# Will this change to a Trainium2 kernel pass its check?

The kernel runs 3 model parts in a row (gemma1b, dsv2, olmo1) on the 8 cores of one Trainium2 chip. It is written with Tile and Bass and kept as a source tree under src/, which a build step joins into one file. The check builds it, runs it in the instruction-level simulator with the race detector on, and compares the outputs with a reference. The source before the change passes.

## The change

~~~diff
--- a/src/common/arena.py
+++ b/src/common/arena.py
@@ -1,7 +1,7 @@
 from types import SimpleNamespace
 from concourse import mybir
 BF16, F32 = mybir.dt.bfloat16, mybir.dt.float32
-CONST, WORK, WEIGHT, END = 0, 8192, 62272, 212800
+CONST, WORK, WEIGHT, END = 0, 7936, 62016, 212800
 class Arena:
     def __init__(self, nc, stack):
         self.nc = nc
--- a/src/common/setup.py
+++ b/src/common/setup.py
@@ -4,7 +4,7 @@
 from src.common.consts import ALU, EPS, FAR, GAINS, LATER, ROWS
 from src.common import tables
 I32 = mybir.dt.int32
-AT = WEIGHT + 136320
+AT = WEIGHT + 138496
 TEMPS = {
     "grow": (AT, [128, 128], BF16),
     "key1": (AT + 256, [128, 8, 48], I32),
--- a/src/dsv2/ffn.py
+++ b/src/dsv2/ffn.py
@@ -3,14 +3,15 @@
 from src.dsv2.config import FIRST, HIDDEN_ROWS, OWN, TILES
 TILES_ROWS = list(enumerate(HIDDEN_ROWS))
 def prepare(env, m):
-    env.nc.gpsimd.memset(m.gu[:, 16 * 1368 :], 0.0)
+    for t in (m.gate, m.up):
+        env.nc.gpsimd.memset(t[:, 16 * 684 :], 0.0)
 def prepare_lower(env, m):
     env.nc.gpsimd.memset(m.down[:, 5, :], 0.0)
 def _lift(nc, s, m, banks, tiles, hid, a, z, tick=None):
     return ffn.lift(
         nc, s, banks, tiles, TILES,
-        lambda i, k: m.gu[:, 1368 * k + 128 * i : 1368 * k + 128 * i + 128],
-        lambda i, k: m.gu[:, 1368 * k + 684 + 128 * i : 1368 * k + 684 + 128 * i + 128],
+        lambda i, k: m.gate[:, 684 * k + 128 * i : 684 * k + 128 * i + 128],
+        lambda i, k: m.up[:, 684 * k + 128 * i : 684 * k + 128 * i + 128],
         lambda k: m.hall2[:, :, k, a:z],
         ACT.Silu, lambda i: m.act[:, i, :], lambda i: hid[: HIDDEN_ROWS[i], i, :], 8 * (z - a), tick,
     )
@@ -23,7 +24,7 @@
     )
 def first(env, m):
     nc, b = env.nc, env.banks
-    with env.lanes.section("dsv2.ffn", [m.hall2, m.gu, m.down, m.act, m.hida, m.hidb, m.parta, *b[:7]]) as s:
+    with env.lanes.section("dsv2.ffn", [m.hall2, m.gate, m.up, m.down, m.act, m.hida, m.hidb, m.parta, *b[:7]]) as s:
         nc.gpsimd.memset(m.hida[:, 5, :], 0.0)
         clear = s.pool.up(nc.gpsimd.memset(m.hidb[:, 5, :], 0.0))
         nc.vector.wait_ge(s.pool.sem, clear)
@@ -32,7 +33,7 @@
         _lower(nc, s, m, b[3:7], range(TILES), m.hida, m.parta, ready, 8 * FIRST)
 def lift_piece(env, m, first, last):
     nc, b = env.nc, env.banks
-    with env.lanes.section("dsv2.lift", [m.hall2, m.gu, m.act, m.hidb, *b[5 : 5 + min(3, last - first)]]) as s:
+    with env.lanes.section("dsv2.lift", [m.hall2, m.gate, m.up, m.act, m.hidb, *b[5 : 5 + min(3, last - first)]]) as s:
         _lift(nc, s, m, b[5:8], TILES_ROWS[first:last], m.hidb, FIRST, OWN)
 def lower_piece(env, m, first, last):
     nc, b = env.nc, env.banks
--- a/src/dsv2/layer.py
+++ b/src/dsv2/layer.py
@@ -11,8 +11,8 @@
         q = m.wq[:].rearrange("p k (h e) -> p k h e", h=2)[:, :, :, 128:192]
         s.pool.up(nc.gpsimd.tensor_copy(m.wqr[:].rearrange("p k (h e) -> p k h e", h=2), q))
 def lift_loads(env, m):
-    both = m.gu[:, : 16 * 1368].rearrange("p (k n) -> p k n", k=16)
-    return [[(m.gu, rows(env, "w_gate"), both[:, :, 0:684]), (m.gu, rows(env, "w_up"), both[:, :, 684:1368])]]
+    body = lambda t: t[:, : 16 * 684].rearrange("p (k n) -> p k n", k=16)
+    return [[(m.gate, rows(env, "w_gate"), body(m.gate))], columns(m.up, rows(env, "w_up"), 2, body(m.up))]
 def lower_loads(env, m):
     down = env.ins["dsv2_w_down"]
     body = down[:640, :].rearrange("(k p) n -> p k n", p=128)
--- a/src/dsv2/plan.py
+++ b/src/dsv2/plan.py
@@ -1,14 +1,15 @@
 from src.common.arena import BF16, F32, WEIGHT as W, WORK as A
 TABLE = {
-    "wkv": (W + 93312, [128, 16, 576], BF16),
-    "wq": (W + 111744, [128, 16, 384], BF16),
-    "lift": (W + 124032, [128, 4, 512], BF16),
-    "wo": (W + 128128, [128, 2, 2048], BF16),
-    "gu": (W, [128, 21984], BF16),
-    "down": (W + 43968, [128, 6, 2048], BF16),
-    "wqr": (W + 144512, [128, 16, 128], BF16),
+    "wkv": (W + 69312, [128, 16, 576], BF16),
+    "wq": (W + 87744, [128, 16, 384], BF16),
+    "wqr": (W + 100032, [128, 16, 128], BF16),
+    "lift": (W + 104128, [128, 4, 512], BF16),
+    "wo": (W + 108224, [128, 2, 2048], BF16),
+    "gate": (W + 116416, [128, 11040], BF16),
+    "up": (W, [128, 11040], BF16),
+    "down": (W + 22080, [128, 6, 2048], BF16),
     "wkr": (A + 25152, [128, 16, 128], BF16),
-    "hall": (W + 136320, [128, 8, 16, 32], BF16),
+    "hall": (W + 138496, [128, 8, 16, 32], BF16),
     "xg": (A + 13280, [128, 16, 32], F32),
     "sq": (A + 15328, [128, 16, 32], BF16),
     "lv": (A + 13280, [128, 4, 256], BF16),
@@ -25,11 +26,11 @@
     "kr": (A + 35040, [128, 2, 256], BF16),
     "v": (A + 36064, [128, 2, 256], BF16),
     "t": (A + 47008, [128, 2, 256], F32),
-    "sm": (W + 144512, [128, 4, 256], F32),
+    "sm": (W + 146688, [128, 4, 256], F32),
     "st": (A + 53888, [128, 16], F32),
-    "p": (W + 136320, [128, 4, 256], F32),
-    "pn": (W + 140416, [128, 4, 256], BF16),
-    "pt": (W + 142464, [128, 2, 2, 256], BF16),
+    "p": (W + 138496, [128, 4, 256], F32),
+    "pn": (W + 142592, [128, 4, 256], BF16),
+    "pt": (W + 144640, [128, 2, 2, 256], BF16),
     "part": (A + 37088, [128, 8, 16, 32], BF16),
     "sums": (A + 22848, [128, 8, 16, 32], BF16),
     "x1": (A + 32480, [128, 16, 32], F32),
--- a/src/gemma1b/plan.py
+++ b/src/gemma1b/plan.py
@@ -4,9 +4,9 @@
     "wv": (W + 4608, [128, 9, 256], BF16),
     "wq": (W + 9216, [128, 9, 256], BF16),
     "wo": (W + 13824, [128, 2, 1152], BF16),
-    "gate": (W + 46080, [128, 9, 864], BF16),
-    "up": (W + 61632, [128, 9, 864], BF16),
-    "down": (W + 77184, [128, 7, 1152], BF16),
+    "gate": (W + 22080, [128, 9, 864], BF16),
+    "up": (W + 37632, [128, 9, 864], BF16),
+    "down": (W + 53184, [128, 7, 1152], BF16),
     "xo": (A, [128, 1152], BF16),
     "xt": (A + 2304, [128, 9, 48], F32),
     "sq": (A + 4032, [128, 9, 48], BF16),
@@ -39,9 +39,9 @@
     "hall": (A + 32800, [128, 8, 9, 48], BF16),
     "act": (A, [128, 3, 256], F32),
     "hida": (A + 3072, [128, 7, 256], BF16),
-    "hidb": (A + 39712, [128, 7, 128], BF16),
+    "hidb": (A + 52096, [128, 7, 128], BF16),
     "parta": (A + 6912, [128, 8, 9, 32], BF16),
-    "partb": (A + 41504, [128, 8, 9, 16], BF16),
+    "partb": (A, [128, 8, 9, 16], BF16),
     "sumsa": (A + 20544, [128, 8, 9, 32], BF16),
     "sumsb": (A + 49792, [128, 8, 9, 16], BF16),
     "fold": (A + 11520, [128, 9, 32], F32),
--- a/src/olmo1/layer.py
+++ b/src/olmo1/layer.py
@@ -1,10 +1,11 @@
 def loads(env, m):
     rows = lambda name: env.ins["olmo1_" + name].rearrange("(k p) n -> p k n", p=128)
     cache = lambda name: env.ins["olmo1_" + name].rearrange("b h s e -> s (b h) e")
+    wo = rows("w_o")
     return [[load] for load in (
         (m.k, cache("k_past")),
         (m.wq, rows("w_q")), (m.wk, rows("w_k")), (m.wv, rows("w_v")),
         (m.v, cache("v_past")),
-        (m.wo, rows("w_o")),
+        (m.wo0, wo[:, 0:8, :]), (m.wo1, wo[:, 8:16, :]),
     )]
 
--- a/src/olmo1/output.py
+++ b/src/olmo1/output.py
@@ -3,10 +3,10 @@
 from src.olmo1.config import SEQS
 def project(env, m):
     nc, lanes, c, b = env.nc, env.lanes, env.c, env.banks
-    with lanes.section("olmo.project", [m.mixall, m.wo, m.y, b[6]]) as s:
+    with lanes.section("olmo.project", [m.mixall, m.wo0, m.wo1, m.y, b[6]]) as s:
         for r in range(8):
             for h in range(2):
-                last = nc.tensor.matmul(b[6][:SEQS, :256], m.mixall[:, r, h, :], m.wo[:, 2 * r + h, :], start=r + h == 0, stop=r + h == 8)
+                last = nc.tensor.matmul(b[6][:SEQS, :256], m.mixall[:, r, h, :], (m.wo0, m.wo1)[r // 4][:, 2 * (r % 4) + h, :], start=r + h == 0, stop=r + h == 8)
         full = s.pe.up(last)
         nc.vector.wait_ge(s.pe.sem, full)
         s.dve.up(nc.vector.tensor_copy(m.y[:SEQS, :], b[6][:SEQS, :256]))
--- a/src/olmo1/plan.py
+++ b/src/olmo1/plan.py
@@ -1,11 +1,12 @@
 from src.common.arena import BF16, F32, WEIGHT as W, WORK as A
 TABLE = {
-    "k": (W + 68544, [128, 96, 128], BF16),
-    "v": (W + 93120, [128, 96, 128], BF16),
-    "wq": (W + 117696, [128, 16, 256], BF16),
-    "wk": (W + 125888, [128, 16, 256], BF16),
-    "wv": (W + 134080, [128, 16, 256], BF16),
-    "wo": (W + 142272, [128, 16, 256], BF16),
+    "k": (W + 71232, [128, 96, 128], BF16),
+    "v": (W + 46656, [128, 96, 128], BF16),
+    "wq": (W + 95808, [128, 16, 256], BF16),
+    "wk": (W + 104000, [128, 16, 256], BF16),
+    "wv": (W + 138496, [128, 16, 256], BF16),
+    "wo0": (W + 112192, [128, 8, 256], BF16),
+    "wo1": (W + 146688, [128, 8, 256], BF16),
     "mean": (A + 11520, [128, 6], F32),
     "cen": (A + 11552, [128, 16, 6], F32),
     "cg": (A + 11936, [128, 16, 6], F32),
--- a/src/schedule.py
+++ b/src/schedule.py
@@ -42,27 +42,12 @@
     t = setup.place(nc, env.arena)
     with tc.manual_schedule():
         gemma_attention(env, g, t)
-        g_ffn.lift(env, g)
-        env.stream.gate()
-        env.stream.run(g_layer.lower_loads(env, g))
-        more = d_layer.attention_loads(env, d)
-        env.stream.run(more[:3])
-        g_ffn.lower(env, g)
-        d_ffn.prepare(env, d)
-        dsv2_attention(env, d, g, more[3:])
-        with Round(tc, [d.sums[:], d.hall2[:]]) as r:
-            r.scatter(0, d.part[:])
-            g_fold.run(env, g, second=True)
-            d_attn_out.run(env, d)
-            env.stream.gate()
-            env.stream.run(d_layer.lower_loads(env, d)[1:])
-            r.gather(1, d.h[:])
-            env.stream.run(o_layer.loads(env, o)[:1])
-            o_cache.run(env, o)
-        store0 = g_output.run(env, g, outs[0])
+        more = gemma_ffn(env, g, d)
+        dsv2_attention(env, d, g, more)
+        store0 = dsv2_out(env, d, g, o, outs)
         d_ffn.first(env, d)
         env.stream.gate()
-        env.stream.run(o_layer.loads(env, o)[1:])
+        env.stream.run(o_layer.loads(env, o)[2:])
         y1, store1 = tail(env, d, o, outs)
         o_output.clear(env, o)
         on_rank0(tc, lambda: (store0(), o_output.residual(env, o, y1), store1()))
@@ -70,34 +55,42 @@
 def gemma_attention(env, g, t):
     nc, tc = env.nc, env.tc
     setup.load_first(nc, env.ins, env.c, t)
-    setup.load_rest(nc, env.ins, env.c, t)
     pid = nc.sync.partition_id()
     g_entry.load(nc, env.ins, g, pid)
     setup.load_own(nc, env.ins, env.c, t, pid)
     env.stream.run(g_layer.attention_loads(env, g))
     nc.scalar.preload_act_table_set(LOG_EXP)
-    setup.fill_first(nc, env.lanes, env.arena, env.c, t)
-    g_entry.run(env, g)
     with Round(tc, [g.hq[:], g.kvall[:], g.ysums[:], g.hall[:]]) as r:
+        setup.fill_first(nc, env.lanes, env.arena, env.c, t)
+        g_entry.run(env, g)
         r.scatter(0, g.hmine[:])
         g_keys.run(env, g)
         r.gather(1, g.kvo[:])
+        setup.load_rest(nc, env.ins, env.c, t)
+        setup.mask(nc, env.lanes, env.c, t)
         g_queries.run(env, g)
-        setup.mask(nc, env.lanes, env.c, t)
+        env.stream.gate()
+        env.stream.run(g_layer.lift_loads(env, g))
         g_scores.run(env, g)
-        env.stream.gate()
-        more = g_layer.lift_loads(env, g)
-        env.stream.run(more[:2])
         g_mix.run(env, g)
         r.scatter(2, g.yhead[:])
         g_attn_out.run(env, g)
         env.stream.gate()
-        env.stream.run(more[2:])
+        env.stream.run(g_layer.lower_loads(env, g))
         r.gather(3, g.h2[:])
         setup.fill_rest(nc, env.lanes, env.arena, env.c, t)
+def gemma_ffn(env, g, d):
+    g_ffn.lift(env, g)
+    env.stream.gate()
+    env.stream.run(d_layer.attention_loads(env, d))
+    d_ffn.prepare(env, d)
+    first, *more = d_layer.lift_loads(env, d)
+    env.stream.batch(*first)
+    g_ffn.lower(env, g)
+    return more
 def dsv2_attention(env, d, g, more):
     nc, tc = env.nc, env.tc
-    with Round(tc, [g.sumsa[:], d.hall[:], d.latall[:], g.sumsb[:]]) as r:
+    with Round(tc, [g.sumsa[:], d.hall[:], d.latall[:]]) as r:
         r.scatter(0, g.parta[:])
         d_layer.pack(env, d)
         nc.scalar.preload_act_table_set(GELU)
@@ -113,16 +106,26 @@
         nc.scalar.preload_act_table_set(GELU)
         g_ffn.lift_piece(env, g, 4, 7)
         nc.scalar.preload_act_table_set(LOG_EXP)
-        g_ffn.lower_piece(env, g, 0, 9)
-        r.scatter(3, g.partb[:])
         d_queries.run(env, d)
         env.stream.gate()
-        env.stream.run(d_layer.lift_loads(env, d))
         d_ffn.prepare_lower(env, d)
-        env.stream.run(d_layer.lower_loads(env, d)[:1])
+        env.stream.run(d_layer.lower_loads(env, d))
         d_keys.run(env, d)
     d_scores.run(env, d)
     d_mix.run(env, d)
+def dsv2_out(env, d, g, o, outs):
+    with Round(env.tc, [d.sums[:], d.hall2[:], g.sumsb[:]]) as r:
+        r.scatter(0, d.part[:])
+        env.stream.run(o_layer.loads(env, o)[:1])
+        g_ffn.lower_piece(env, g, 0, 9)
+        r.scatter(2, g.partb[:])
+        d_attn_out.run(env, d)
+        env.stream.gate()
+        env.stream.run(o_layer.loads(env, o)[1:2])
+        r.gather(1, d.h[:])
+        o_cache.run(env, o, 0, 48)
+        g_fold.run(env, g, second=True)
+    return g_output.run(env, g, outs[0])
 def tail(env, d, o, outs):
     nc, tc = env.nc, env.tc
     with Round(tc, [d.sumsa[:], o.hall[:], o.mixall[:], d.sumsb[:]]) as r:
@@ -137,13 +140,13 @@
         d_ffn.lift_piece(env, d, 2, 6)
         nc.scalar.preload_act_table_set(LOG_EXP)
         o_token.run(env, o)
-        d_ffn.lower_piece(env, d, 0, 4)
+        o_cache.run(env, o, 48, 96)
+        d_ffn.lower_piece(env, d, 0, 16)
+        r.scatter(3, d.partb[:])
         o_scores.run(env, o)
         o_mix.run(env, o)
         r.gather(2, o.mix[:])
-        d_ffn.lower_piece(env, d, 4, 16)
-        r.scatter(3, d.partb[:])
+        d_fold.run(env, d, second=True)
         o_output.project(env, o)
-        d_fold.run(env, d, second=True)
     return d_output.run(env, d, outs[1])
 
~~~

## Review

The change moves WORK and WEIGHT, reorders loads and splits tiles. Which files does src/ hold?

~~~text
$ wc -l src/*
    1 src/NAME
  206 src/build.py
   22 src/common/arena.py
   38 src/common/consts.py
   11 src/common/env.py
   42 src/common/exchange.py
   46 src/common/ffn.py
   32 src/common/heads.py
   17 src/common/leave.py
   17 src/common/norms.py
   37 src/common/order.py
  115 src/common/setup.py
   14 src/common/softmax.py
   28 src/common/stream.py
   19 src/common/tables.py
   25 src/dsv2/attn_out.py
    7 src/dsv2/config.py
   18 src/dsv2/entry.py
   40 src/dsv2/ffn.py
   13 src/dsv2/fold.py
   33 src/dsv2/keys.py
   25 src/dsv2/latent.py
   20 src/dsv2/layer.py
   19 src/dsv2/mix.py
   11 src/dsv2/output.py
   46 src/dsv2/plan.py
   26 src/dsv2/queries.py
   21 src/dsv2/scores.py
   41 src/gemma1b/attn_out.py
    8 src/gemma1b/config.py
   31 src/gemma1b/entry.py
   38 src/gemma1b/ffn.py
   26 src/gemma1b/fold.py
   25 src/gemma1b/keys.py
   15 src/gemma1b/layer.py
   18 src/gemma1b/mix.py
   11 src/gemma1b/output.py
   50 src/gemma1b/plan.py
   19 src/gemma1b/queries.py
   40 src/gemma1b/scores.py
   17 src/main.py
   22 src/olmo1/cache.py
    8 src/olmo1/config.py
   24 src/olmo1/entry.py
    9 src/olmo1/layer.py
   13 src/olmo1/mix.py
   26 src/olmo1/output.py
   34 src/olmo1/plan.py
   41 src/olmo1/scores.py
   31 src/olmo1/token.py
  148 src/schedule.py
 1644 total
~~~

How do lines 80 to 148 of src/schedule.py order the phases before the change?

~~~text
$ cat -n src/schedule.py | sed -n '80,148p'
80	    g_entry.run(env, g)
81	    with Round(tc, [g.hq[:], g.kvall[:], g.ysums[:], g.hall[:]]) as r:
82	        r.scatter(0, g.hmine[:])
83	        g_keys.run(env, g)
84	        r.gather(1, g.kvo[:])
85	        g_queries.run(env, g)
86	        setup.mask(nc, env.lanes, env.c, t)
87	        g_scores.run(env, g)
88	        env.stream.gate()
89	        more = g_layer.lift_loads(env, g)
90	        env.stream.run(more[:2])
91	        g_mix.run(env, g)
92	        r.scatter(2, g.yhead[:])
93	        g_attn_out.run(env, g)
94	        env.stream.gate()
95	        env.stream.run(more[2:])
96	        r.gather(3, g.h2[:])
97	        setup.fill_rest(nc, env.lanes, env.arena, env.c, t)
98	def dsv2_attention(env, d, g, more):
99	    nc, tc = env.nc, env.tc
100	    with Round(tc, [g.sumsa[:], d.hall[:], d.latall[:], g.sumsb[:]]) as r:
101	        r.scatter(0, g.parta[:])
102	        d_layer.pack(env, d)
103	        nc.scalar.preload_act_table_set(GELU)
104	        g_ffn.lift_piece(env, g, 0, 4)
105	        nc.scalar.preload_act_table_set(LOG_EXP)
106	        g_fold.run(env, g, second=False)
107	        env.stream.gate()
108	        env.stream.run(more)
109	        d_entry.run(env, d)
110	        r.gather(1, d.h[:])
111	        d_latent.run(env, d)
112	        r.gather(2, d.lat[:])
113	        nc.scalar.preload_act_table_set(GELU)
114	        g_ffn.lift_piece(env, g, 4, 7)
115	        nc.scalar.preload_act_table_set(LOG_EXP)
116	        g_ffn.lower_piece(env, g, 0, 9)
117	        r.scatter(3, g.partb[:])
118	        d_queries.run(env, d)
119	        env.stream.gate()
120	        env.stream.run(d_layer.lift_loads(env, d))
121	        d_ffn.prepare_lower(env, d)
122	        env.stream.run(d_layer.lower_loads(env, d)[:1])
123	        d_keys.run(env, d)
124	    d_scores.run(env, d)
125	    d_mix.run(env, d)
126	def tail(env, d, o, outs):
127	    nc, tc = env.nc, env.tc
128	    with Round(tc, [d.sumsa[:], o.hall[:], o.mixall[:], d.sumsb[:]]) as r:
129	        r.scatter(0, d.parta[:])
130	        nc.scalar.preload_act_table_set(SILU)
131	        d_ffn.lift_piece(env, d, 0, 2)
132	        nc.scalar.preload_act_table_set(LOG_EXP)
133	        d_fold.run(env, d, second=False)
134	        o_entry.run(env, o, d.y1t)
135	        r.gather(1, o.h[:])
136	        nc.scalar.preload_act_table_set(SILU)
137	        d_ffn.lift_piece(env, d, 2, 6)
138	        nc.scalar.preload_act_table_set(LOG_EXP)
139	        o_token.run(env, o)
140	        d_ffn.lower_piece(env, d, 0, 4)
141	        o_scores.run(env, o)
142	        o_mix.run(env, o)
143	        r.gather(2, o.mix[:])
144	        d_ffn.lower_piece(env, d, 4, 16)
145	        r.scatter(3, d.partb[:])
146	        o_output.project(env, o)
147	        d_fold.run(env, d, second=True)
148	    return d_output.run(env, d, outs[1])
~~~

Lines 80 to 148 show one Round per phase, with indices passed in rising order. The changed dsv2_out passes 0, 2, 1. How does src/common/exchange.py count and wait by index?

~~~text
$ cat -n src/common/exchange.py | sed -n '1,42p'
1	from concourse import mybir
2	from concourse.libnrt import get_dma_mask_from_physical, logical_to_physical_core_id, PhysicalAddress
3	CHIP = [list(range(8))]
4	class Round:
5	    def __init__(self, tc, into):
6	        self.tc, self.into = tc, into
7	    def __enter__(self):
8	        self.ctx = self.tc.collective(replica_groups=CHIP, shared_outs=self.into, sems=len(self.into))
9	        self.cc = self.ctx.__enter__()
10	        return self
11	    def __exit__(self, *exc):
12	        return self.ctx.__exit__(*exc)
13	    def _send(self, i, mine, **how):
14	        count = self.cc.remote_dma_broadcast_einops(self.into[i], mine, remote_sem=self.cc.sems[i], **how)
15	        self.cc.wait_inc(self.cc.sems[i], count, acquire=[self.into[i]])
16	    def gather(self, i, mine, pattern="R p n t -> S p R n t"):
17	        self._send(i, mine, repeat=pattern)
18	    def scatter(self, i, mine, pattern="R p S n t -> S p R n t"):
19	        self._send(i, mine, rearrange=pattern)
20	def _route(arm, rank):
21	    phys = logical_to_physical_core_id(arm.logical - arm.logical % 8 + rank, arm.node_id_4)
22	    to = PhysicalAddress.from_phys(phys, node_id=arm.node_id_4)
23	    return to.pnc, to.rid, get_dma_mask_from_physical(int(arm) % 128, phys)
24	def to_rank0(tc, every, mine):
25	    nc = tc.nc
26	    nc.sync.dma_start(every[0], mine)
27	    with tc.collective(replica_groups=CHIP, shared_outs=[every[:]], sems=1, stream="rows") as cc:
28	        (arrived,) = cc.sems
29	        for arm in tc.SwitchCoreId(engines=[mybir.EngineType.Pool], n=128):
30	            rank = arm.logical % 8
31	            if rank:
32	                pid, rid, mask = _route(arm, 0)
33	                cc.remote_dma(every[rank], mine, remote_sem=arrived, pid=pid, routing_id=rid, dma_engine_mask=mask)
34	            else:
35	                cc.wait_entry_barrier(synchronizes=[every[:]])
36	                phys = [logical_to_physical_core_id(arm.logical + r, arm.node_id_4) for r in range(8)]
37	                total = sum(get_dma_mask_from_physical(p, phys[0]).bit_count() for p in phys[1:])
38	                cc.wait_inc(arrived, total, acquire=[every[:]])
39	def on_rank0(tc, body):
40	    for arm in tc.SwitchCoreId(engines=[mybir.EngineType.SP], n=128):
41	        if arm.logical % 8 == 0:
42	            body()
~~~

What do gate, run and batch in src/common/stream.py wait on and which queues do they use, since the change moves many of them?

~~~text
$ cat -n src/common/stream.py | sed -n '1,28p'
1	class Stream:
2	    DEPTH = 8
3	    def __init__(self, tc):
4	        self.tc, self.turn = tc, 0
5	        self.sems = [tc.alloc_semaphore(f"stream{i}") for i in range(self.DEPTH)]
6	        self.pace, self.ticks, self.need = tc.alloc_semaphore("pace"), 0, 0
7	    def tick(self):
8	        self.tc.nc.tensor.nop().then_inc(self.pace, 1)
9	        self.ticks += 1
10	    def gate(self):
11	        self.need = self.ticks
12	    def batch(self, *loads):
13	        sem = self.sems[self.turn % self.DEPTH]
14	        tensors = list({id(load[0]): load[0] for load in loads}.values())
15	        with self.tc.tile_critical(name=f"load{self.turn}", done={(sem, 16 * len(loads)): [t[:] for t in tensors]}):
16	            if self.need:
17	                self.tc.nc.sync.wait_ge(self.pace, self.need)
18	                self.need = 0
19	            for tensor, source, *dst in loads:
20	                self.tc.nc.sync.dma_start(dst[0] if dst else tensor[:], source).then_inc(sem, 16)
21	        self.turn += 1
22	    def run(self, batches):
23	        for loads in batches:
24	            self.batch(*loads)
25	def columns(tensor, source, count, dst=None):
26	    dst = tensor[:] if dst is None else dst
27	    step = source.shape[2] // count
28	    return [(tensor, source[:, :, at : at + step], dst[:, :, at : at + step]) for at in range(0, source.shape[2], step)]
~~~

How does src/common/order.py build sections around the tiles that it lists?

~~~text
$ cat -n src/common/order.py | sed -n '1,37p'
1	ENGINES = ("pe", "act", "dve", "pool")
2	class Line:
3	    def __init__(self, sem):
4	        self.sem, self.n = sem, 0
5	    def up(self, ins):
6	        ins.then_inc(self.sem, 1)
7	        self.n += 1
8	        return self.n
9	class Section:
10	    def __init__(self, tc, name, sems, uses):
11	        self.tc, self.name, self.uses, self.done = tc, name, list(uses), {}
12	        self.lines = {e: Line(sems[e]) for e in ENGINES}
13	        self.early = set()
14	    def __enter__(self):
15	        self.pe, self.act, self.dve, self.pool = (self.lines[e] for e in ENGINES)
16	        self.ctx = self.tc.tile_critical(name=self.name, done=self.done)
17	        self.ctx.__enter__()
18	        return self
19	    def free(self, line, count, *tensors):
20	        self.done.setdefault((line.sem, count), []).extend(t[:] for t in tensors)
21	        self.early |= {id(t) for t in tensors}
22	    def __exit__(self, *exc):
23	        if exc[0] is None:
24	            last = [t[:] for t in self.uses if id(t) not in self.early]
25	            for line in self.lines.values():
26	                if line.n:
27	                    self.done.setdefault((line.sem, line.n), []).extend(last)
28	        return self.ctx.__exit__(*exc)
29	class Lanes:
30	    RING = 4
31	    def __init__(self, tc):
32	        self.tc, self.turn = tc, 0
33	        self.sets = [{e: tc.alloc_semaphore(f"lane_{e}{i}") for e in ENGINES} for i in range(self.RING)]
34	    def section(self, name, uses):
35	        sems = self.sets[self.turn % self.RING]
36	        self.turn += 1
37	        return Section(self.tc, name, sems, uses)
~~~

Exchange.py counts per index; stream.py gates a load batch on the tensor pace; order.py frees only listed tiles. The room for constants below WORK shrinks by 256 bytes. Which gemma tiles lie where?

~~~text
$ cat -n src/gemma1b/plan.py | sed -n '1,50p'
1	from src.common.arena import BF16, F32, WEIGHT as W, WORK as A
2	TABLE = {
3	    "wk": (W, [128, 9, 256], BF16),
4	    "wv": (W + 4608, [128, 9, 256], BF16),
5	    "wq": (W + 9216, [128, 9, 256], BF16),
6	    "wo": (W + 13824, [128, 2, 1152], BF16),
7	    "gate": (W + 46080, [128, 9, 864], BF16),
8	    "up": (W + 61632, [128, 9, 864], BF16),
9	    "down": (W + 77184, [128, 7, 1152], BF16),
10	    "xo": (A, [128, 1152], BF16),
11	    "xt": (A + 2304, [128, 9, 48], F32),
12	    "sq": (A + 4032, [128, 9, 48], BF16),
13	    "xg": (A + 4896, [128, 9, 48], F32),
14	    "rs": (A + 49600, [128, 48], F32),
15	    "kprod": (A + 6624, [128, 4, 48], F32),
16	    "ksq": (A + 7392, [128, 2, 48], BF16),
17	    "krs": (A + 7584, [128, 48], F32),
18	    "kvo": (A + 7776, [128, 4, 48], BF16),
19	    "kvall": (A + 8160, [128, 8, 4, 48], BF16),
20	    "hmine": (A + 11232, [128, 8, 9, 24], BF16),
21	    "hq": (A + 39712, [128, 8, 9, 24], BF16),
22	    "vt": (A + 47008, [128, 2, 384], BF16),
23	    "v": (A + 43168, [128, 3, 256], BF16),
24	    "qprod": (A + 15168, [128, 4, 192], F32),
25	    "qsq": (A + 18240, [128, 2, 192], BF16),
26	    "qrs": (A + 19008, [128, 192], F32),
27	    "qt": (A + 19776, [128, 2, 192], BF16),
28	    "sm": (A + 20544, [128, 2, 384], F32),
29	    "p": (A + 23616, [128, 2, 384], F32),
30	    "pn": (A + 26688, [128, 2, 384], BF16),
31	    "pt": (A + 28224, [128, 3, 192], BF16),
32	    "st": (A + 29376, [128, 16], F32),
33	    "mix": (A + 29440, [128, 2, 192], BF16),
34	    "yhead": (A + 15168, [128, 8, 9, 24], BF16),
35	    "ysums": (A + 49792, [128, 8, 9, 24], BF16),
36	    "t": (A + 30208, [128, 9, 48], F32),
37	    "h2": (A + 31936, [128, 9, 48], BF16),
38	    "x1": (A + 45280, [128, 9, 48], F32),
39	    "hall": (A + 32800, [128, 8, 9, 48], BF16),
40	    "act": (A, [128, 3, 256], F32),
41	    "hida": (A + 3072, [128, 7, 256], BF16),
42	    "hidb": (A + 39712, [128, 7, 128], BF16),
43	    "parta": (A + 6912, [128, 8, 9, 32], BF16),
44	    "partb": (A + 41504, [128, 8, 9, 16], BF16),
45	    "sumsa": (A + 20544, [128, 8, 9, 32], BF16),
46	    "sumsb": (A + 49792, [128, 8, 9, 16], BF16),
47	    "fold": (A + 11520, [128, 9, 32], F32),
48	    "fsq": (A + 12672, [128, 9, 32], BF16),
49	    "nat": (A + 47008, [128, 1152], BF16),
50	}
~~~

Where do the dsv2 tiles lie in the WORK region and which of them share bytes with the moved gemma hidb and partb?

~~~text
$ cat -n src/dsv2/plan.py | sed -n '1,46p'
1	from src.common.arena import BF16, F32, WEIGHT as W, WORK as A
2	TABLE = {
3	    "wkv": (W + 93312, [128, 16, 576], BF16),
4	    "wq": (W + 111744, [128, 16, 384], BF16),
5	    "lift": (W + 124032, [128, 4, 512], BF16),
6	    "wo": (W + 128128, [128, 2, 2048], BF16),
7	    "gu": (W, [128, 21984], BF16),
8	    "down": (W + 43968, [128, 6, 2048], BF16),
9	    "wqr": (W + 144512, [128, 16, 128], BF16),
10	    "wkr": (A + 25152, [128, 16, 128], BF16),
11	    "hall": (W + 136320, [128, 8, 16, 32], BF16),
12	    "xg": (A + 13280, [128, 16, 32], F32),
13	    "sq": (A + 15328, [128, 16, 32], BF16),
14	    "lv": (A + 13280, [128, 4, 256], BF16),
15	    "h": (A + 16352, [128, 16, 32], BF16),
16	    "rs": (A + 17376, [128, 32], F32),
17	    "lat": (A + 17504, [128, 5, 32], BF16),
18	    "latg": (A + 17824, [128, 4, 32], F32),
19	    "lsq": (A + 18336, [128, 4, 32], BF16),
20	    "lrs": (A + 18592, [128, 32], F32),
21	    "mix": (A + 18720, [128, 2, 256], BF16),
22	    "latall": (A + 29920, [128, 8, 5, 32], BF16),
23	    "q": (A + 32480, [128, 3, 256], BF16),
24	    "kn": (A + 34016, [128, 2, 256], BF16),
25	    "kr": (A + 35040, [128, 2, 256], BF16),
26	    "v": (A + 36064, [128, 2, 256], BF16),
27	    "t": (A + 47008, [128, 2, 256], F32),
28	    "sm": (W + 144512, [128, 4, 256], F32),
29	    "st": (A + 53888, [128, 16], F32),
30	    "p": (W + 136320, [128, 4, 256], F32),
31	    "pn": (W + 140416, [128, 4, 256], BF16),
32	    "pt": (W + 142464, [128, 2, 2, 256], BF16),
33	    "part": (A + 37088, [128, 8, 16, 32], BF16),
34	    "sums": (A + 22848, [128, 8, 16, 32], BF16),
35	    "x1": (A + 32480, [128, 16, 32], F32),
36	    "hall2": (A + 3328, [128, 8, 16, 32], BF16),
37	    "act": (A + 34560, [128, 3, 208], F32),
38	    "hida": (A + 19744, [128, 6, 48], BF16),
39	    "hidb": (A + 20736, [128, 6, 208], BF16),
40	    "parta": (A + 23232, [128, 8, 16, 6], BF16),
41	    "sumsa": (A + 24768, [128, 8, 16, 6], BF16),
42	    "partb": (A + 37920, [128, 8, 16, 26], BF16),
43	    "sumsb": (A + 44576, [128, 8, 16, 26], BF16),
44	    "y1t": (A + 51232, [128, 16, 32], BF16),
45	    "nat": (A + 26304, [128, 2048], BF16),
46	}
~~~

Where do the olmo tiles lie in the WORK region, since o_cache now runs in two pieces?

~~~text
$ cat -n src/olmo1/plan.py | sed -n '1,34p'
1	from src.common.arena import BF16, F32, WEIGHT as W, WORK as A
2	TABLE = {
3	    "k": (W + 68544, [128, 96, 128], BF16),
4	    "v": (W + 93120, [128, 96, 128], BF16),
5	    "wq": (W + 117696, [128, 16, 256], BF16),
6	    "wk": (W + 125888, [128, 16, 256], BF16),
7	    "wv": (W + 134080, [128, 16, 256], BF16),
8	    "wo": (W + 142272, [128, 16, 256], BF16),
9	    "mean": (A + 11520, [128, 6], F32),
10	    "cen": (A + 11552, [128, 16, 6], F32),
11	    "cg": (A + 11936, [128, 16, 6], F32),
12	    "sq": (A + 12320, [128, 16, 6], BF16),
13	    "rs": (A + 12512, [128, 8], F32),
14	    "h": (A + 12544, [128, 16, 6], BF16),
15	    "hall": (A + 13280, [128, 8, 16, 6], BF16),
16	    "qk": (A + 14816, [128, 192], BF16),
17	    "turned": (A + 15200, [128, 192], F32),
18	    "qr": (A + 15968, [128, 192], BF16),
19	    "vt": (A + 16352, [128, 96], F32),
20	    "prod": (A + 16736, [128, 96], F32),
21	    "s": (A + 17120, [128, 96], F32),
22	    "st": (A + 17504, [128, 16], F32),
23	    "p": (A + 17568, [128, 128], F32),
24	    "pn": (A + 18080, [128, 128], BF16),
25	    "pt": (A + 18336, [128, 96], BF16),
26	    "new": (A + 18528, [128, 128], F32),
27	    "t": (A + 19040, [128, 96], F32),
28	    "mix": (A + 19424, [128, 2, 48], BF16),
29	    "mixall": (A + 52256, [128, 8, 2, 48], BF16),
30	    "y": (A + 11520, [128, 256], BF16),
31	    "x": (A + 30400, [128, 2048], BF16),
32	    "yall": (A + 3328, [128, 8, 256], BF16),
33	    "out": (A + 7424, [128, 2048], BF16),
34	}
~~~

How large are the constants placed below WORK, since WORK falls from 8192 to 7936?

~~~text
$ cat -n src/common/consts.py | sed -n '1,38p'
1	import math
2	from concourse import mybir
3	from src.common.arena import BF16, CONST, F32
4	ALU, ACT = mybir.AluOpType, mybir.ActivationFunctionType
5	FAR = -1e30
6	D1, D2 = math.sqrt(1152.0), math.sqrt(2048.0)
7	GAINS = {
8	    "gemma1b_g_a": (0, 9, 1.0, D1), "gemma1b_g_a2": (9, 9, 1.0, D1), "gemma1b_g_m": (18, 9, 1.0, D1), "gemma1b_g_m2": (27, 9, 1.0, D1),
9	    "gemma1b_g_kn": (36, 2, 0.0, 16.0), "gemma1b_g_qn": (38, 2, 0.0, 1.0),
10	    "dsv2_g_a": (40, 16, 0.0, D2), "dsv2_g_m": (56, 16, 0.0, D2), "dsv2_g_c": (72, 4, 0.0, math.sqrt(512.0)), "olmo1_g_a": (76, 16, 0.0, D2),
11	}
12	LATER = 40
13	ROWS = 94
14	TABLE = {
15	    "ident": (CONST, [128, 128], BF16),
16	    "ones": (CONST + 256, [128, 128], BF16),
17	    "ident32": (CONST + 512, [128, 128], F32),
18	    "turn32": (CONST + 1024, [128, 128], BF16),
19	    "turn64": (CONST + 1280, [128, 128], BF16),
20	    "gain": (CONST + 1536, [128, ROWS], F32),
21	    "mask1": (CONST + 1920, [128, 2, 384], BF16),
22	    "mask2": (CONST + 3456, [128, 2, 256], BF16),
23	    "cos2": (CONST + 4480, [128, 256], BF16),
24	    "sin2": (CONST + 4992, [128, 256], BF16),
25	    "pos": (CONST + 5504, [128, 6], F32),
26	    "eps": (CONST + 7424, [128, 4], F32),
27	    "ones32": (CONST + 7456, [128, 1], F32),
28	    "cos1": (CONST + 5536, [128, 48], BF16),
29	    "sin1": (CONST + 5632, [128, 48], BF16),
30	    "cosq": (CONST + 5728, [128, 192], BF16),
31	    "sinq": (CONST + 6112, [128, 192], BF16),
32	    "y0t": (CONST + 6528, [128, 9, 48], BF16),
33	}
34	EPS = [1152 * 1e-6, 256 * 1e-6, 2048 * 1e-6, 512 * 1e-6]
35	LOG_EXP, GELU, SILU = "natural_log_exp_and_others", "gelu_apprx_tanh_and_others", "silu_and_others"
36	def gain(c, name):
37	    first, rows, _, _ = GAINS[name]
38	    return c.gain[:, first : first + rows]
~~~

The plans give W ends: d.up 22080, d.down 46656, g.down 69312, d.wo 116416, d.gate 138496, d.sm 150784, equal to END minus WEIGHT; constants end at 7460. Which tiles does dsv2 attn_out touch?

~~~text
$ cat -n src/dsv2/attn_out.py | sed -n '1,25p'
1	from src.common import ffn, norms
2	from src.common.consts import ALU, SILU, gain
3	from src.dsv2.config import GEMMA_TILES as G, OWN, TILES
4	def run(env, m):
5	    nc, lanes, c, b = env.nc, env.lanes, env.c, env.banks
6	    uses = [m.sums, m.x1, m.sq, m.xg, m.rs, m.h, c.y0t, c.ident, c.ones, c.gain, c.eps, b[6], b[7]]
7	    with lanes.section("dsv2.attn_out", uses) as s:
8	        pe, act, dve = s.pe, s.act, s.dve
9	        full = ffn.fold(nc, pe, c.ident, b[7], lambda r: m.sums[:, r, :, :], TILES * OWN, env.stream.tick)
10	        y = b[7][:, : TILES * OWN].rearrange("p (n t) -> p n t", n=TILES)
11	        x = c.y0t[:, :, :OWN]
12	        nc.vector.wait_ge(pe.sem, full)
13	        dve.up(nc.vector.tensor_tensor(m.x1[:, :G, :], x, y[:, :G, :], ALU.add))
14	        x1 = dve.up(nc.vector.tensor_tensor(m.x1[:, G:, :], x[:, : TILES - G, :], y[:, G:, :], ALU.add))
15	        nc.scalar.wait_ge(dve.sem, x1)
16	        sq = act.up(norms.squares(nc, m.sq[:], m.x1[:]))
17	        nc.vector.wait_ge(dve.sem, x1)
18	        xg = dve.up(nc.vector.tensor_tensor(m.xg[:], m.x1[:], norms.over_tokens(gain(c, "dsv2_g_m"), OWN), ALU.mult))
19	        nc.tensor.wait_ge(act.sem, sq)
20	        total = pe.up(norms.total(nc, c.ones, b[6][:, :OWN], lambda k: m.sq[:, k, :], TILES))
21	        root = norms.root(nc, s, m.rs[:], b[6][:, :OWN], c.eps[:, 2:3], (pe, total))
22	        nc.scalar.preload_act_table_set(SILU)
23	        nc.vector.wait_ge(act.sem, root)
24	        nc.vector.wait_ge(dve.sem, xg)
25	        dve.up(nc.vector.tensor_tensor(m.h[:], m.xg[:], norms.over_tiles(m.rs[:], TILES), ALU.mult))
~~~

dsv2.attn_out reads c.y0t before the second gemma fold has run in the changed order. Which columns of y0t does the second gemma fold write?

~~~text
$ cat -n src/gemma1b/fold.py | sed -n '1,26p'
1	from src.common import ffn, norms
2	from src.common.consts import ALU, gain
3	from src.gemma1b.config import FIRST, OWN, TILES
4	def run(env, m, second):
5	    nc, lanes, c, b = env.nc, env.lanes, env.c, env.banks
6	    a, z = (FIRST, OWN) if second else (0, FIRST)
7	    t = z - a
8	    sums = m.sumsb if second else m.sumsa
9	    uses = [sums, m.fold, m.fsq, m.rs, m.x1, c.y0t, c.ident, c.ones, c.gain, c.eps, b[7], b[6]]
10	    with lanes.section("gemma.fold", uses) as s:
11	        pe, act, dve = s.pe, s.act, s.dve
12	        full = ffn.fold(nc, pe, c.ident, b[7], lambda r: sums[:, r, :, :], TILES * t, None if second else env.stream.tick)
13	        y = b[7][:, : TILES * t].rearrange("p (n t) -> p n t", n=TILES)
14	        sq, yg = m.fsq[:, :, :t], m.fold[:, :, :t]
15	        nc.scalar.wait_ge(pe.sem, full)
16	        got = act.up(norms.squares(nc, sq, y))
17	        nc.tensor.wait_ge(act.sem, got)
18	        total = pe.up(norms.total(nc, c.ones, b[6][:, :t], lambda k: m.fsq[:, k, :t], TILES))
19	        nc.vector.wait_ge(act.sem, got)
20	        gained = dve.up(nc.vector.tensor_tensor(yg, y, norms.over_tokens(gain(c, "gemma1b_g_m2"), t), ALU.mult))
21	        root = norms.root(nc, s, m.rs[:, :t], b[6][:, :t], c.eps[:, 0:1], (pe, total))
22	        nc.vector.wait_ge(act.sem, root)
23	        nc.vector.wait_ge(dve.sem, gained)
24	        scaled = dve.up(nc.vector.tensor_tensor(yg, yg, norms.over_tiles(m.rs[:, :t], TILES), ALU.mult))
25	        nc.vector.wait_ge(dve.sem, scaled)
26	        dve.up(nc.vector.tensor_tensor(c.y0t[:, :, a:z], yg, m.x1[:, :, a:z], ALU.add))
~~~

What are the values of FIRST and OWN?

~~~text
$ grep -rnE '^(FIRST|OWN|PAIRS|TILES|SEQS|HIDDEN|FIRST, |.*OWN =)|columns\(|return \[|dma_start\(m\.|memset\(m\.|m\.k\[|m\.x\[' src
src/olmo1/config.py:3:PAIRS = HEADS * SEQS
src/olmo1/output.py:14:    env.nc.gpsimd.memset(m.x[:SEQS, :], 0.0)
src/olmo1/output.py:17:        env.nc.sync.dma_start(m.x[6 * r : 6 * r + 6, :], y1[r, 0:6, :])
src/olmo1/output.py:23:        s.dve.up(nc.vector.tensor_tensor(m.out[:SEQS, :], m.x[:SEQS, :], m.yall[:SEQS, :, :].rearrange("p c f -> p (c f)"), ALU.add))
src/olmo1/layer.py:4:    return [[load] for load in (
src/olmo1/cache.py:14:                end = nc.tensor.transpose(bank[:, 128 * i : 128 * i + 128], m.k[:, at + i, :], c.ident[:, :])
src/olmo1/cache.py:16:            dst = m.k[:, at : at + 8, :].rearrange("p n e -> p (n e)")
src/olmo1/scores.py:11:            last = nc.tensor.matmul(b[0][:, pair : pair + 1], m.k[:, cached(pair), :], m.qr[:, pair : pair + 1], start=True, stop=True)
src/gemma1b/config.py:3:OWN = 48
src/gemma1b/config.py:4:FIRST = 32
src/gemma1b/config.py:5:HIDDEN = 864
src/gemma1b/config.py:6:HIDDEN_TILES = [(m * 128, min(128, HIDDEN - m * 128)) for m in range(7)]
src/gemma1b/layer.py:6:    return [[(w, rows(env, name))] for w, name in ((m.wk, "w_k"), (m.wv, "w_v"), (m.wq, "w_q"), (m.wo, "w_o"))]
src/gemma1b/layer.py:8:    up = columns(m.up, rows(env, "w_up"), 2)
src/gemma1b/layer.py:9:    return [[(m.gate, rows(env, "w_gate"))], [up[0]], [up[1]]]
src/gemma1b/layer.py:15:    return [[(m.down, body, m.down[:, :full, :]), (m.down, down[128 * full :, :], m.down[:tail, full, :])]]
src/gemma1b/ffn.py:4:TILES_ROWS = [(i, rows) for i, (_, rows) in enumerate(HIDDEN_TILES)]
src/gemma1b/entry.py:7:    nc.sync.dma_start(m.xo[:OWN, :], ins["gemma1b_x"].rearrange("(j c) d -> c j d", c=8)[bass.ds(pid, 1), :, :].rearrange("o j d -> (o j) d"))
src/common/stream.py:25:def columns(tensor, source, count, dst=None):
src/common/stream.py:28:    return [(tensor, source[:, :, at : at + step], dst[:, :, at : at + step]) for at in range(0, source.shape[2], step)]
src/dsv2/config.py:1:WIDTH, TILES, OWN = 2048, 16, 32
src/dsv2/config.py:6:HIDDEN, HIDDEN_ROWS = 684, [128] * 5 + [44]
src/dsv2/config.py:7:FIRST = 6
src/dsv2/layer.py:5:    return [[(w, rows(env, name))] for w, name in ((m.wkv, "w_kv"), (m.wq, "w_q"), (m.lift, "w_lift"), (m.wo, "w_o"))]
src/dsv2/layer.py:15:    return [[(m.gu, rows(env, "w_gate"), both[:, :, 0:684]), (m.gu, rows(env, "w_up"), both[:, :, 684:1368])]]
src/dsv2/layer.py:19:    parts = [*columns(m.down, body, 4, m.down[:, :5, :]), (m.down, down[640:, :], m.down[:44, 5, :])]
src/dsv2/layer.py:20:    return [parts[:2], parts[2:]]
src/dsv2/ffn.py:4:TILES_ROWS = list(enumerate(HIDDEN_ROWS))
src/dsv2/ffn.py:6:    env.nc.gpsimd.memset(m.gu[:, 16 * 1368 :], 0.0)
src/dsv2/ffn.py:8:    env.nc.gpsimd.memset(m.down[:, 5, :], 0.0)
src/dsv2/ffn.py:27:        nc.gpsimd.memset(m.hida[:, 5, :], 0.0)
src/dsv2/ffn.py:28:        clear = s.pool.up(nc.gpsimd.memset(m.hidb[:, 5, :], 0.0))
src/dsv2/keys.py:7:        clear = pool.up(nc.gpsimd.memset(m.kr[:], 0.0))
src/build.py:152:        return [x.decode() for x in lines]
~~~

The last lines showed FIRST 32 and OWN 48 for gemma and OWN 32 for dsv2, so the second gemma fold writes y0t columns 32 to 47, which dsv2.attn_out does not read. The internal handling of reused done semaphores by Tile stays unread.

## Verdict

1. The change repacks SBUF, loads weights earlier, splits olmo.cache, moves gemma's second lower behind dsv2_attention and moves gemma's second fold, which already ran after dsv2_attention, behind dsv2.attn_out.
2. Memory: constants end at 7460, below 7936. From W, d.down ends at 46656, g.down at 69312, d.wo at 116416, d.gate at 138496 and d.sm at 150784, which is END. The new g.hidb covers A+52096 to A+53888 and meets g.ysums, used in gemma_attention before hidb is written, and d.y1t and o.mixall, both used in tail after g.lower_piece. The new g.partb at A shares bytes with g.act, whose last lift piece runs earlier.
3. Early fold reader: dsv2.attn_out now precedes the second gemma fold, but it reads y0t columns 0 to 31 and that fold writes 32 to 47.
4. Round order 0, 2, 1, and 3 before 2 in tail: each slot is counted separately. Each send comes in the same order on each core.
5. Weights: gate and up keep 96 zero columns, and the largest read ends at 11028 of 11040.
6. Open: the reuse of the 8 load semaphores and 4 lane sets lies in Tile code that was not read. By batch order, the first consumer of each dsv2 load likely comes before its reuse. This weighs most, and it likely holds.

Forecast: passes.

## The check

~~~text
tile_stack_gemma1b_dsv2_olmo1.py: 49 modules, 1495 lines
Relative error of output 0 in the simulator: 5.047e-03
Relative error of output 1 in the simulator: 6.667e-03
Relative error of output 2 in the simulator: 7.557e-03
1 passed
~~~

## What the pass rests on

The check passed on the changed kernel with three outputs within 7.557e-03. The choice to test is gemma hidb at A+52096, which must last through dsv2.mix. Does dsv2/mix.py write all of d.part before dsv2_out?

~~~text
$ cat -n src/dsv2/mix.py | sed -n '1,19p'
1	from src.common import ffn
2	from src.dsv2.config import TILES
3	def run(env, m):
4	    nc, lanes, c, b = env.nc, env.lanes, env.c, env.banks
5	    with lanes.section("dsv2.mix", [m.v, m.pt, m.mix, m.wo, m.part, *b[:6]]) as s:
6	        pe, dve = s.pe, s.dve
7	        ready = []
8	        for h in range(2):
9	            for k in range(2):
10	                last = nc.tensor.matmul(b[h][:, :256], m.v[:, k, 128 * h : 128 * h + 128], m.pt[:, h, k, :], start=k == 0, stop=k == 1)
11	            full = pe.up(last)
12	            nc.vector.wait_ge(pe.sem, full)
13	            ready.append(dve.up(nc.vector.tensor_copy(m.mix[:, h, :], b[h][:, :256])))
14	        ffn.lower(
15	            nc, s, b[2:6], range(TILES), 2,
16	            lambda n, k: m.wo[:, k, 128 * n : 128 * n + 128],
17	            lambda k: m.mix[:, k, :], ready,
18	            lambda n: m.part[:, :, n, :], 256, lambda bank: bank.rearrange("p (c t) -> p c t", c=8),
19	        )
~~~

Yes: dsv2/mix.py lines 14 to 18 write part for each of 16 tiles n, in dsv2_attention, ahead of dsv2_out. With hidb back at A+39712 its 1792 bytes end at A+41504, inside part, A+37088 to A+45280. Does the check then refuse the read in lower_piece?

In the changed kernel gemma hidb is written by lift_piece in dsv2_attention but read by lower_piece in dsv2_out, behind dsv2.mix. Its place at A+52096 guards it from d.part, which dsv2.mix writes over A+37088 to A+45280. At the old A+39712 the waits between the sections likely still order each access, but the matmuls of lower_piece would find bytes of dsv2_part where gemma_hidb was. The failure should be a bad read of another tensor's bytes, with no race.

~~~diff
--- a/src/gemma1b/plan.py
+++ b/src/gemma1b/plan.py
@@ -39,7 +39,7 @@
     "hall": (A + 32800, [128, 8, 9, 48], BF16),
     "act": (A, [128, 3, 256], F32),
     "hida": (A + 3072, [128, 7, 256], BF16),
-    "hidb": (A + 52096, [128, 7, 128], BF16),
+    "hidb": (A + 39712, [128, 7, 128], BF16),
     "parta": (A + 6912, [128, 8, 9, 32], BF16),
     "partb": (A, [128, 8, 9, 16], BF16),
     "sumsa": (A + 20544, [128, 8, 9, 32], BF16),
~~~

Bad read: the build should succeed, and in the simulator a tensor-engine matmul of gemma lower_piece reading gemma_hidb is likely reported as potentially conflicting with dsv2_part; no race detector name should appear.

~~~text
tile_stack_gemma1b_dsv2_olmo1.py: 49 modules, 1495 lines
E   concourse.bass_interp.WorkerFailure: Worker process crashed during simulation: 1 (exit code 1), 2 (exit code 1), 3 (exit code 1), 4 (exit code 1), 5 (exit code 1), 6 (exit code 1), 7 (exit code 1), 8 (exit code 1)
E   Worker 1 raised RuntimeError: Attempt to read data for sbuf tensor timed_kernel/gemma_hidb_151 (id: 64) accessed memory that's potentially conflicting with
E     - timed_kernel/dsv2_part_190 (debug: Some(OpDebugInfo(OpDebugInfoData { op_name: None, tensorizer_id: None, filename: Some("tile_stack_gemma1b_dsv2_olmo1.py"), lineno: Some(22), bass_funcname: Some("common_arena__Arena.lay"), kernel_name: Some("test_tile_stack_gemma1b_dsv2_olmo1:timed_kernel"), 
E    [len(self.mem_ids) = 157]
E   caused by RuntimeError: in instruction I-1662: OpDebugInfo(OpDebugInfoData { op_name: None, tensorizer_id: None, filename: Some("tile_stack_gemma1b_dsv2_olmo1.py"), lineno: Some(228), bass_funcname: Some("common_ffn__lower"), kernel_name: Some("test_tile_stack_gemma1b_dsv2_olmo1:timed_kernel"), 
E   (The other workers' errors are in this exception's `raised`, and on stderr.)
1 failed
~~~

## Why

The changed kernel passed. One part of that rests on src/gemma1b/plan.py: hidb moves from A+39712 to A+52096, and lower_piece now reads it in dsv2_out, after dsv2.mix has written part over A+37088 to A+45280. With hidb alone put back, all eight workers crashed; worker 1 reported a read of gemma_hidb in common_ffn__lower as potentially conflicting with dsv2_part. That run isolates this placement only; the other moved tiles, the slot orders and the reuse of load and lane semaphores were not tested separately. In these versions, hidb held where its last read came before dsv2.mix wrote the shared bytes, or where it lay outside part, and failed where dsv2.mix wrote them between the writing and the reading of hidb.

Read before the verdict: src/schedule.py:80-148, src/common/exchange.py:1-42, src/common/stream.py:1-28, src/common/order.py:1-37, src/gemma1b/plan.py:1-50, src/dsv2/plan.py:1-46, src/olmo1/plan.py:1-34, src/common/consts.py:1-38, src/dsv2/attn_out.py:1-25, src/gemma1b/fold.py:1-26.
